# Will this change to a Trainium2 kernel pass its check?

The kernel runs 3 model parts in a row (pe, gru, lumina) on the 8 cores of one Trainium2 chip. It is written with Tile and Bass and kept as a source tree under src/, which a build step joins into one file. The check builds it, runs it in the instruction-level simulator with the race detector on, and compares the outputs with a reference. The source before the change passes.

## The change

~~~diff
--- a/src/common/rope.py
+++ b/src/common/rope.py
@@ -1,23 +1,27 @@
 from src.common.names import ALU, P
 class Tables:
-    def __init__(self, wide, banks):
-        self.wide, self.banks, self.turned, self.copied = wide, banks, {}, {}
-    def add(self, k, angles, out):
-        nc, sb, g = k.nc, k.sb, len(self.copied)
-        n, slot = angles.shape[1], 4 * (g % 2)
-        k.pool.after(k.pe, self.turned.get(g - 2))
-        for h in range(2):
-            src = angles.unsqueeze(3).broadcast_to([P, n, 32, 2])
-            spread = k.pool.mark(nc.gpsimd.tensor_copy(self.wide[:, slot : slot + n, h], src))
-        ps = sb.bank_bf(self.banks[g % 2])
+    def __init__(self, wide, bank):
+        self.wide, self.bank, self.turned, self.copied = wide, bank, 0, 0
+    def add(self, k, jobs):
+        nc, sb = k.nc, k.sb
+        k.pool.after(k.pe, self.turned)
+        for i, (angles, _) in enumerate(jobs):
+            n = angles.shape[1]
+            for h in range(2):
+                src = angles.unsqueeze(3).broadcast_to([P, n, 32, 2])
+                spread = k.pool.mark(nc.gpsimd.tensor_copy(self.wide[:, 4 * i : 4 * i + n, h], src))
         k.pe.after(k.pool, spread)
-        k.pe.after(k.act, self.copied.get(g - 2))
-        for t in range(n):
-            src = self.wide[:, slot + t].rearrange("p h i two -> p (h i two)")
-            inst = nc.tensor.transpose(ps[:, t * P : (t + 1) * P], src, sb.k_ident[:, :])
-        self.turned[g] = k.pe.mark(inst)
-        k.act.after(k.pe, self.turned[g])
-        self.copied[g] = k.act.mark(nc.scalar.copy(out, ps[:, 0 : n * P].rearrange("p (t c b) -> p t c b", c=8, b=16)))
+        k.pe.after(k.act, self.copied)
+        ps = sb.bank_bf(self.bank)
+        for i, (angles, _) in enumerate(jobs):
+            for t in range(angles.shape[1]):
+                src = self.wide[:, 4 * i + t].rearrange("p h i two -> p (h i two)")
+                inst = nc.tensor.transpose(ps[:, (4 * i + t) * P : (4 * i + t + 1) * P], src, sb.k_ident[:, :])
+        self.turned = k.pe.mark(inst)
+        k.act.after(k.pe, self.turned)
+        for i, (angles, out) in enumerate(jobs):
+            cols = ps[:, 4 * i * P : (4 * i + angles.shape[1]) * P]
+            self.copied = k.act.mark(nc.scalar.copy(out, cols.rearrange("p (t c b) -> p t c b", c=8, b=16)))
 class Turn:
     cos = sin = done = turned = None
 def rotate(k, raw, raw_mark, n, cos, sin, bank, bank_free, t1, t2, before, outs, adder):
--- a/src/lumina/enter.py
+++ b/src/lumina/enter.py
@@ -3,7 +3,7 @@
 from src.common.names import ALU, P
 from src.lumina import load, mod
 from src.lumina.config import EPS, KC, SHIFT_A, XC
-BANK_X, BANK_N, BANKS_ANGLES = 5, 6, (4, 7)
+BANK_X, BANK_N, BANK_ANGLES = 5, 6, 7
 def turn(k, rows, mark, bank, out, copier):
     ps = k.sb.bank_bf(bank)[:, 0 : XC * 32]
     k.pe.after(*mark)
@@ -43,10 +43,9 @@
     for line, mark in free:
         k.pe.after(line, mark)
     batch.done(k.pool)
-    tables = rope.Tables(sb.l_angx, BANKS_ANGLES)
-    for i, out in enumerate((sb.l_cosT, sb.l_sinT)):
-        tables.add(k, sb.l_angn[:, i], out[:, :].rearrange("p (c s b) -> p s c b", s=2, b=16))
-    return tables.copied[1]
+    angles = rope.Tables(sb.l_angx, BANK_ANGLES)
+    angles.add(k, [(sb.l_angn[:, i], out[:, :].rearrange("p (c s b) -> p s c b", s=2, b=16)) for i, out in enumerate((sb.l_cosT, sb.l_sinT))])
+    return angles.copied
 def blank(k):
     nc, sb = k.nc, k.sb
     nc.vector.memset(sb.l_qa[64:128, :, :], 0.0)
--- a/src/pe/first.py
+++ b/src/pe/first.py
@@ -3,6 +3,7 @@
 from src.pe.config import CHUNKS, TILES, columns
 LAST = {3: 0, 7: 1, 9: 2}
 ROTATE = {8: 0, 10: 1, 12: 2}
+ANGLES = {6: 0, 9: 1, 11: 2}
 IDLE = {1: 3, 2: 3, 3: 3, 7: 2, 9: 2}
 def blank(k):
     nc, sb = k.nc, k.sb
@@ -15,8 +16,7 @@
     p.blank = blank(k)
     tables.use(k, tables.GATES)
     loads.consts.done(k.pe)
-    jobs = [(sb.pe_angn[:, i, c[0] : c[0] + c[1]], columns(out, c)) for c in CHUNKS for i, out in enumerate((sb.pe_cosT, sb.pe_sinT))]
-    angles = rope.Tables(sb.pe_angx, (4, 5))
+    angles = rope.Tables(sb.pe_angx, project.BANK_SPARE)
     norm.stats(k, n, 0, loads.x[0])
     norm.rows(k, n, 0)
     norm.stats(k, n, 1, loads.x[1])
@@ -30,22 +30,23 @@
             norm.rows(k, n, t)
         if t - 1 < TILES:
             norm.scale(k, n, t - 1)
+            k.pe.after(k.act, angles.copied)
             norm.turn(k, n, t - 1, (0, 1), project.BANK_SPARE, IDLE.get(t - 1, 0))
         if t == 3:
             scaled, bias = project.fold(k, loads.qkv, loads.early)
-        if 5 <= t < 8:
+        i = ANGLES.get(t)
+        if i is not None:
             loads.angles.done(k.pool)
-            angles.add(k, *jobs[2 * t - 10])
-            angles.add(k, *jobs[2 * t - 9])
+            c = CHUNKS[i]
+            angles.add(k, [(sb.pe_angn[:, a, c[0] : c[0] + c[1]], columns(out, c)) for a, out in enumerate((sb.pe_cosT, sb.pe_sinT))])
         i = ROTATE.get(t)
         if i is not None:
-            k.pe.after(k.act, angles.copied[5])
-            project.turn(k, p, i, CHUNKS[i], angles.copied[5], k.dve if i == 2 else k.pool)
+            project.turn(k, p, i, CHUNKS[i], angles.copied, k.dve if i == 2 else k.pool)
             project.values(k, p, i, CHUNKS[i], marks[i][2], bias)
         i = LAST.get(t - 1)
         if i is not None:
             marks[i] = project.products(k, p, i, CHUNKS[i], [(k.act, n.copied[t - 1]), (k.dve, scaled)])
             project.raw(k, p, i, CHUNKS[i][3], marks[i])
-    k.norms, p.last = n, marks[2][2]
+    k.norms, p.last, p.angles = n, marks[2][2], angles.copied
     return p
 
--- a/src/pe/layer.py
+++ b/src/pe/layer.py
@@ -36,6 +36,7 @@
         k.stream.push(key, out, in_, [(k.dve, k.norms.rows[TILES - 1])])
     for key, out, in_ in lumina_load.mod_weights(k)[:1]:
         k.stream.push(key, out, in_, [(k.pe, projected.last)])
+    k.pe.after(k.act, projected.angles)
     k.cols = vectors.turn(k, loads.late, project.BANK_SPARE)
     silu = mod.condition(k, (k.pool, k.cols))
     s = attention.run(k, projected)
~~~

## Review

The change merges the cosine and sine table jobs into one call and moves both to a single bank. The diff also changes the order in the first layer loop. This reads src/pe/first.py: where do table additions, norm turns, projections and the spare bank stand in each step?

~~~text
$ cat -n src/pe/first.py | sed -n '1,60p'
1	from src.common import rope, tables
2	from src.pe import norm, project
3	from src.pe.config import CHUNKS, TILES, columns
4	LAST = {3: 0, 7: 1, 9: 2}
5	ROTATE = {8: 0, 10: 1, 12: 2}
6	IDLE = {1: 3, 2: 3, 3: 3, 7: 2, 9: 2}
7	def blank(k):
8	    nc, sb = k.nc, k.sb
9	    k.pool.chain(nc.gpsimd.memset(sb.pe_va[:, :, 64:192], 1.0))
10	    k.pool.chain(nc.gpsimd.memset(sb.pe_qa[64:128, :, :], 0.0))
11	    return k.pool.chain(nc.gpsimd.memset(sb.pe_ka[64:128, :, :], 1.0))
12	def run(k, loads):
13	    sb = k.sb
14	    n, p = norm.Norm(), project.Chunks()
15	    p.blank = blank(k)
16	    tables.use(k, tables.GATES)
17	    loads.consts.done(k.pe)
18	    jobs = [(sb.pe_angn[:, i, c[0] : c[0] + c[1]], columns(out, c)) for c in CHUNKS for i, out in enumerate((sb.pe_cosT, sb.pe_sinT))]
19	    angles = rope.Tables(sb.pe_angx, (4, 5))
20	    norm.stats(k, n, 0, loads.x[0])
21	    norm.rows(k, n, 0)
22	    norm.stats(k, n, 1, loads.x[1])
23	    norm.rows(k, n, 1)
24	    norm.scale(k, n, 0)
25	    norm.turn(k, n, 0, (0, 1), project.BANK_SPARE, 10)
26	    marks = {}
27	    for t in range(2, TILES + 3):
28	        if t < TILES:
29	            norm.stats(k, n, t, loads.x[t])
30	            norm.rows(k, n, t)
31	        if t - 1 < TILES:
32	            norm.scale(k, n, t - 1)
33	            norm.turn(k, n, t - 1, (0, 1), project.BANK_SPARE, IDLE.get(t - 1, 0))
34	        if t == 3:
35	            scaled, bias = project.fold(k, loads.qkv, loads.early)
36	        if 5 <= t < 8:
37	            loads.angles.done(k.pool)
38	            angles.add(k, *jobs[2 * t - 10])
39	            angles.add(k, *jobs[2 * t - 9])
40	        i = ROTATE.get(t)
41	        if i is not None:
42	            k.pe.after(k.act, angles.copied[5])
43	            project.turn(k, p, i, CHUNKS[i], angles.copied[5], k.dve if i == 2 else k.pool)
44	            project.values(k, p, i, CHUNKS[i], marks[i][2], bias)
45	        i = LAST.get(t - 1)
46	        if i is not None:
47	            marks[i] = project.products(k, p, i, CHUNKS[i], [(k.act, n.copied[t - 1]), (k.dve, scaled)])
48	            project.raw(k, p, i, CHUNKS[i][3], marks[i])
49	    k.norms, p.last = n, marks[2][2]
50	    return p
~~~

The diff names project.BANK_SPARE as the new bank of the first layer tables. Which lines of src/ name BANK_SPARE, BANKS_ANGLES, pe_angx, l_angx or the copied angles?

~~~text
$ grep -rnE 'BANK_SPARE|BANKS_ANGLES|BANK_ANGLES|_angx|_angn|angles|cosT|sinT|rope\.' src
src/pe/first.py:18:    jobs = [(sb.pe_angn[:, i, c[0] : c[0] + c[1]], columns(out, c)) for c in CHUNKS for i, out in enumerate((sb.pe_cosT, sb.pe_sinT))]
src/pe/first.py:19:    angles = rope.Tables(sb.pe_angx, (4, 5))
src/pe/first.py:25:    norm.turn(k, n, 0, (0, 1), project.BANK_SPARE, 10)
src/pe/first.py:33:            norm.turn(k, n, t - 1, (0, 1), project.BANK_SPARE, IDLE.get(t - 1, 0))
src/pe/first.py:37:            loads.angles.done(k.pool)
src/pe/first.py:38:            angles.add(k, *jobs[2 * t - 10])
src/pe/first.py:39:            angles.add(k, *jobs[2 * t - 9])
src/pe/first.py:42:            k.pe.after(k.act, angles.copied[5])
src/pe/first.py:43:            project.turn(k, p, i, CHUNKS[i], angles.copied[5], k.dve if i == 2 else k.pool)
src/pe/layer.py:14:        self.angles, self.own = Batch(tc, "angles"), Batch(tc, "own")
src/pe/layer.py:22:    load.angles(k, loads.angles)
src/pe/layer.py:39:    k.cols = vectors.turn(k, loads.late, project.BANK_SPARE)
src/pe/project.py:4:BANK_Q, BANK_K, BANKS_TURN, BANK_V, BANK_SPARE = 2, 3, (4, 5), 6, 7
src/pe/project.py:70:        s.turns[i, which] = rope.rotate(
src/pe/project.py:71:            k, sb.pe_qb[:, which, 0:n], (k.act, s.raw[i, which]), n, sb.pe_cosT[:, cols], sb.pe_sinT[:, cols], BANKS_TURN[which],
src/pe/plan.py:21:    ("pe_cosT", A0 + 44544, (P, 1280), BF, "start", "qkv"),
src/pe/plan.py:22:    ("pe_sinT", A0 + 47104, (P, 1280), BF, "start", "qkv"),
src/pe/plan.py:25:    ("pe_angn", A0 + 52224, (P, 2, 10, 32), BF, "start", "qkv"),
src/pe/plan.py:26:    ("pe_angx", W_DN + 43008, (P, 8, 2, 32, 2), BF, "start", "qkv"),
src/pe/load.py:7:def angles(k, batch):
src/pe/load.py:9:        batch.load(k.nc.scalar, k.sb.pe_angn[:, i], k.ins[name][:, :].rearrange("(t p) d -> p t d", p=128))
src/gru/steps.py:5:BANKS_A, BANKS_B, BANK_SPARE = (0, 1), (2, 3), 7
src/gru/steps.py:89:            warm(k, BANK_SPARE, 9)
src/schedule.py:26:        lumina.heads(k, early, beside.angles, x, y1)
src/common/rope.py:5:    def add(self, k, angles, out):
src/common/rope.py:7:        n, slot = angles.shape[1], 4 * (g % 2)
src/common/rope.py:10:            src = angles.unsqueeze(3).broadcast_to([P, n, 32, 2])
src/lumina/output.py:6:BANKS, BANK_SUM, BANKS_NORM, BANK_SPARE = (0, 1, 2, 6), 7, (3, 4), 5
src/lumina/output.py:25:    warm(k, BANK_SPARE, 20)
src/lumina/output.py:39:        lambda i: warm(k, BANK_SPARE, (4, 6)[i]),
src/lumina/output.py:44:    warm(k, BANK_SPARE, 16)
src/lumina/layer.py:4:BANK_SPARE = 7
src/lumina/layer.py:13:        self.k, self.batch, self.angles = k, enter.load_angles(k), None
src/lumina/layer.py:14:    def turn_angles(self, first):
src/lumina/layer.py:15:        self.angles = enter.tables(self.k, self.batch, first)
src/lumina/layer.py:16:        self.k.pe.after(self.k.act, self.angles)
src/lumina/layer.py:19:        return [lambda: free.extend(first()), lambda: self.turn_angles(free)]
src/lumina/layer.py:20:def heads(k, early, angles, x, y1):
src/lumina/layer.py:24:    warm(k, BANK_SPARE, 8)
src/lumina/layer.py:26:    turns, v = project.run(k, h, angles, ones)
(55 lines in all)
~~~

This reads src/pe/project.py: which waits guard the tables and the banks it uses?

~~~text
$ cat -n src/pe/project.py | sed -n '1,80p'
1	from src.common import rope
2	from src.common.names import ACT, ALU, P
3	from src.pe.config import CHUNKS, KC
4	BANK_Q, BANK_K, BANKS_TURN, BANK_V, BANK_SPARE = 2, 3, (4, 5), 6, 7
5	def fold(k, weights, early):
6	    nc, sb = k.nc, k.sb
7	    weights.done(k.pe)
8	    early.done(k.pe)
9	    ps, pv = sb.bank(BANK_Q), sb.bank(BANK_K)[:, 0:P]
10	    for i in range(2):
11	        for c in range(KC):
12	            nc.tensor.matmul(ps[:, i : i + 1], lhsT=sb.w_qkv[:, i, c], rhs=sb.v_ba[:, c : c + 1], start=(c == 0), stop=False)
13	        inst = nc.tensor.matmul(ps[:, i : i + 1], lhsT=sb.v_bqkv[:, i], rhs=sb.k_ones[0:1, 0:1], start=False, stop=True)
14	    qk = k.pe.mark(inst)
15	    for c in range(KC):
16	        nc.tensor.matmul(pv, lhsT=sb.v_ba[:, c : c + 1].broadcast_to([P, P]), rhs=sb.w_qkv[:, 2, c], start=(c == 0), stop=False)
17	    v = k.pe.mark(nc.tensor.matmul(pv, lhsT=sb.k_ones[0:1, :], rhs=sb.v_bqkv[:, 2], start=False, stop=True))
18	    early.done(k.dve)
19	    gains = k.dve.mark(nc.vector.tensor_copy(sb.v_gaf[:, :], sb.v_ga[:, :]))
20	    k.dve.after(k.pe, qk)
21	    nc.vector.tensor_copy(sb.v_cqk[:, :], ps[:, 0:2])
22	    k.act.after(k.pe, v)
23	    bias = k.act.mark(nc.scalar.copy(sb.pe_cvb[:, :], pv))
24	    k.dve.after(k.pe, v)
25	    k.dve.after(k.dve, gains)
26	    for c in range(KC):
27	        inst = nc.vector.tensor_scalar_mul(sb.w_qkv[:, :, c], sb.w_qkv[:, :, c], sb.v_gaf[:, c : c + 1])
28	    return k.dve.mark(inst), bias
29	class Chunks:
30	    def __init__(self):
31	        self.raw, self.turns, self.values = {}, {}, {}
32	def products(k, s, i, chunk, ready):
33	    nc, sb = k.nc, k.sb
34	    _, _, t0, n, _, _ = chunk
35	    for line, mark in ready:
36	        k.pe.after(line, mark)
37	    marks = []
38	    for which, bank in enumerate((BANK_Q, BANK_K)):
39	        ps = sb.bank(bank)[:, 0:n]
40	        k.pe.after(k.act, s.raw.get((i - 1, which)))
41	        for c in range(KC):
42	            inst = nc.tensor.matmul(ps, lhsT=sb.w_qkv[:, which, c], rhs=sb.pe_hT[:, c, t0 : t0 + n], start=(c == 0), stop=(c == KC - 1))
43	        marks.append(k.pe.mark(inst))
44	    ps = sb.bank(BANK_V)[:, 0:n]
45	    k.pe.after(k.dve, s.values.get(i - 1))
46	    for t in range(n // P):
47	        for c in range(KC):
48	            at = t0 + t * P
49	            inst = nc.tensor.matmul(ps[:, t * P : (t + 1) * P], lhsT=sb.pe_hT[:, c, at : at + P], rhs=sb.w_qkv[:, 2, c], start=(c == 0), stop=(c == KC - 1))
50	    marks.append(k.pe.mark(inst))
51	    return marks
52	def raw(k, s, i, n, marks):
53	    for which, bank in enumerate((BANK_Q, BANK_K)):
54	        k.act.after(k.pe, marks[which])
55	        before = s.turns.get((i - 1, which))
56	        if before:
57	            k.act.after(k.pool, before.cos)
58	        s.raw[i, which] = k.act.mark(
59	            k.nc.scalar.activation(out=k.sb.pe_qb[:, which, 0:n], in_=k.sb.bank(bank)[:, 0:n], func=ACT.Identity, bias=k.sb.v_cqk[:, which : which + 1], scale=1.0)
60	        )
61	def turn(k, s, i, chunk, tables, adder):
62	    sb = k.sb
63	    _, _, t0, n, _, _ = chunk
64	    cols = slice(t0, t0 + n)
65	    k.pool.after(k.act, tables)
66	    k.dve.after(k.act, tables)
67	    for which, dst in enumerate((sb.pe_qa, sb.pe_ka)):
68	        outs = [(slice(0, 64), dst[0:64, 0, cols]), (slice(64, 128), dst[0:64, 1, cols])]
69	        before = s.turns.get((i - 1, which))
70	        s.turns[i, which] = rope.rotate(
71	            k, sb.pe_qb[:, which, 0:n], (k.act, s.raw[i, which]), n, sb.pe_cosT[:, cols], sb.pe_sinT[:, cols], BANKS_TURN[which],
72	            (k.dve, before.sin if before else None), sb.pe_t1[:, which, 0:n], sb.pe_t2[:, which, 0:n], before, outs, adder,
73	        )
74	def values(k, s, i, chunk, mark, bias):
75	    nc, sb = k.nc, k.sb
76	    _, _, t0, n, _, _ = chunk
77	    ps = sb.bank(BANK_V)[:, 0:n].rearrange("p (t f) -> p t f", f=P)
78	    a, tiles = t0 // P, n // P
79	    k.dve.after(k.pe, mark)
80	    k.dve.after(k.act, bias)
~~~

first.py lines 25 and 33 pass BANK_SPARE, which is bank 7, into norm.turn. This reads src/pe/norm.py: what does norm.turn write in that bank and with which waits?

~~~text
$ cat -n src/pe/norm.py | sed -n '1,80p'
1	from src.common import consts
2	from src.common.warm import warm
3	from src.common.names import ALU, P
4	from src.pe.config import CHUNKS, EPS, KC
5	class Norm:
6	    def __init__(self):
7	        self.stats, self.roots, self.rows, self.turned, self.copied = {}, {}, {}, {}, {}
8	def stats(k, s, t, x_batch):
9	    nc, sb, slot = k.nc, k.sb, t % 3
10	    x = sb.pe_x[:, t]
11	    x_batch.done(k.dve)
12	    nc.vector.bn_stats(sb.v_st[:, slot, 0], x[:, 0:512])
13	    m = k.dve.mark(nc.vector.bn_stats(sb.v_st[:, slot, 1], x[:, 512:1024]))
14	    k.dve.after(k.dve, m)
15	    s.stats[t] = k.dve.mark(nc.vector.bn_aggr(sb.v_mv[:, slot], sb.v_st[:, slot].rearrange("p a b -> p (a b)")))
16	def rows(k, s, t):
17	    nc, sb, slot = k.nc, k.sb, t % 3
18	    rs = sb.v_rs[:, slot : slot + 1]
19	    k.pool.after(k.dve, s.stats[t])
20	    k.pool.chain(nc.gpsimd.tensor_scalar_add(rs, sb.v_mv[:, slot, 1:2], EPS))
21	    s.roots[t] = k.pool.mark(consts.inverse_root(k, rs, 1))
22	def scale(k, s, t):
23	    nc, sb, slot = k.nc, k.sb, t % 3
24	    k.dve.after(k.pool, s.roots[t])
25	    k.dve.after(k.dve, s.stats[t])
26	    k.dve.after(k.pe, s.turned.get(t - 4))
27	    s.rows[t] = k.dve.mark(
28	        nc.vector.tensor_scalar(out=sb.pe_hn[:, t % 4], in0=sb.pe_x[:, t], scalar1=sb.v_mv[:, slot, 0:1], scalar2=sb.v_rs[:, slot : slot + 1], op0=ALU.subtract, op1=ALU.mult)
29	    )
30	def turn(k, s, t, banks, spare, idle):
31	    nc, sb, bank = k.nc, k.sb, banks[t % 2]
32	    ps = sb.bank_bf(bank).rearrange("p (k t) -> p k t", k=KC)
33	    warm(k, spare, idle)
34	    k.pe.after(k.dve, s.rows[t])
35	    k.pe.after(k.act, s.copied.get(t - 2))
36	    for c in range(KC):
37	        inst = nc.tensor.transpose(ps[:, c], sb.pe_hn[:, t % 4, c:1024:KC], sb.k_ident[:, :])
38	    s.turned[t] = k.pe.mark(inst)
39	    first, blocks, at, n, _, _ = CHUNKS[min(t // 4, 2)]
40	    dst = sb.pe_hT[:, :, at : at + n].rearrange("p k (c i b) -> p k i c b", c=8, i=blocks)[:, :, t - first]
41	    k.act.after(k.pe, s.turned[t])
42	    s.copied[t] = k.act.mark(nc.scalar.copy(dst, ps.rearrange("p k (c b) -> p k c b", b=16)))
~~~

The new Tables starts its marks at the number 0, where the old get gave None. Which lines define after, mark, chain, done and bank_bf?

~~~text
$ grep -rnE 'def (after|mark|chain|done|bank_bf|bank|warm|load)\b|^class |CHUNKS *=|TILES *=' src
src/main.py:11:class Kern:
src/pe/norm.py:5:class Norm:
src/pe/config.py:5:TILES = TOKENS // P
src/pe/config.py:10:CHUNKS = ((0, 4, 0, 512, 64, 0), (4, 4, 512, 512, 64, 64), (8, 2, 1024, 256, 32, 128))
src/pe/layer.py:10:class Loads:
src/pe/project.py:29:class Chunks:
src/pe/plan.py:3:X_TILES = W_DN + 45056
src/pe/attention.py:9:class State:
src/gru/layer.py:16:class Entry:
src/gru/steps.py:7:class Steps:
src/common/warm.py:1:def warm(k, bank, count):
src/common/arena.py:16:class Arena:
src/common/arena.py:31:    def bank(self, first, count=1):
src/common/arena.py:33:    def bank_bf(self, first, count=1):
src/common/lines.py:1:class Line:
src/common/lines.py:7:    def mark(self, inst):
src/common/lines.py:11:    def chain(self, inst):
src/common/lines.py:15:    def after(self, line, value):
src/common/lines.py:19:class Batch:
src/common/lines.py:22:    def load(self, engine, out, in_):
src/common/lines.py:26:    def done(self, line):
src/common/stream.py:2:class Stream:
src/common/results.py:2:class Rows:
src/common/consts.py:19:def load(k, batch):
src/common/rope.py:2:class Tables:
src/common/rope.py:21:class Turn:
src/common/exchange.py:1:class Exchange:
src/common/softmax.py:2:class Pass:
src/build.py:43:class Module:
src/build.py:158:def load(name):
src/lumina/config.py:5:TILES = TOKENS // P
src/lumina/layer.py:11:class Beside:
~~~

The grep showed layer.py line 39 turning vectors in the spare bank. This reads src/pe/layer.py: what stands between the last table copy and later users of bank 7?

~~~text
$ cat -n src/pe/layer.py | sed -n '1,70p'
1	from src.common import consts, tables, vectors
2	from src.common.lines import Batch
3	from src.common.warm import warm
4	from src.gru import layer as gru_layer
5	from src.lumina import layer as lumina_layer
6	from src.lumina import load as lumina_load
7	from src.lumina import mod
8	from src.pe import attention, first, load, mlp, output, project
9	from src.pe.config import TILES
10	class Loads:
11	    def __init__(self, k):
12	        tc = k.tc
13	        self.early, self.late, self.consts, self.qkv = (Batch(tc, n) for n in ("early", "late", "consts", "qkv"))
14	        self.angles, self.own = Batch(tc, "angles"), Batch(tc, "own")
15	        self.x = [Batch(tc, f"x{t}") for t in range(TILES)]
16	def start(k):
17	    loads = Loads(k)
18	    load.x_tiles(k, loads.x)
19	    consts.load(k, loads.consts)
20	    load.projection_weights(k, loads.qkv)
21	    vectors.load_early(k, loads.early)
22	    load.angles(k, loads.angles)
23	    vectors.load_late(k, loads.late)
24	    return loads
25	def run(k):
26	    nc, sb = k.nc, k.sb
27	    loads = start(k)
28	    loads.x[TILES - 1].done(k.sp)
29	    for key, out, in_ in (*load.output_weights(k), *load.up_weights(k), *load.down_weights(k)[:4]):
30	        k.stream.push(key, out, in_)
31	    projected = first.run(k, loads)
32	    for which in range(2):
33	        k.sp.after(projected.turns[2, which].adder, projected.turns[2, which].done)
34	    load.own_rows(k, loads.own)
35	    for key, out, in_ in load.down_weights(k)[4:]:
36	        k.stream.push(key, out, in_, [(k.dve, k.norms.rows[TILES - 1])])
37	    for key, out, in_ in lumina_load.mod_weights(k)[:1]:
38	        k.stream.push(key, out, in_, [(k.pe, projected.last)])
39	    k.cols = vectors.turn(k, loads.late, project.BANK_SPARE)
40	    silu = mod.condition(k, (k.pool, k.cols))
41	    s = attention.run(k, projected)
42	    warm(k, 5, 12)
43	    x_mark = output.own_transposed(k, loads.own, (2, 3), (s.max_ring.read[s.max_ring.count - 1],) * 2)
44	    for key, out, in_ in lumina_load.mod_weights(k)[1:]:
45	        k.stream.push(key, out, in_, [(k.dve, x_mark)])
46	    def idle(i):
47	        if i == 0:
48	            k.pe.after(k.dve, s.divided[2, 1])
49	            k.mod = mod.columns(k, silu, 0, 9)
50	        else:
51	            warm(k, 6, 8)
52	            mod.send(k, k.mod)
53	    h2 = output.run(k, x_mark, s, idle)
54	    tables.use(k, tables.GELU)
55	    act, x2_mark = mlp.up(k, h2)
56	    tables.use(k, tables.GATES)
57	    for line in (k.act, k.dve):
58	        k.x.departed(line, k.x.sent)
59	    gru_layer.prefetch(k)
60	    lumina_layer.prefetch_early(k)
61	    entry = gru_layer.Entry(k, gru_layer.small_loads(k, [(k.pe, k.wo_done)]))
62	    return mlp.down(k, act, x2_mark, entry.chunk), entry
~~~

The diff also changes the Lumina tables. The grep showed lumina/layer.py making the tables through turn_angles. This reads that file: which engine waits follow the tables and which bank 7 users come after?

~~~text
$ cat -n src/lumina/layer.py | sed -n '1,60p'
1	from src.common import tables
2	from src.common.warm import warm
3	from src.lumina import attention, enter, load, mlp, mod, output, project
4	BANK_SPARE = 7
5	def prefetch_early(k):
6	    for key, out, in_ in load.projection_weights(k):
7	        k.stream.push(key, out, in_, [(k.pe, k.up_done[7])])
8	def prefetch_late(k):
9	    for key, out, in_ in load.mlp_weights(k):
10	        k.stream.push(key, out, in_, [(k.pe, k.down_done)])
11	class Beside:
12	    def __init__(self, k):
13	        self.k, self.batch, self.angles = k, enter.load_angles(k), None
14	    def turn_angles(self, first):
15	        self.angles = enter.tables(self.k, self.batch, first)
16	        self.k.pe.after(self.k.act, self.angles)
17	    def calls(self, first):
18	        free = []
19	        return [lambda: free.extend(first()), lambda: self.turn_angles(free)]
20	def heads(k, early, angles, x, y1):
21	    sb = k.sb
22	    y1.send(k, 0, 64, sb.g_y1[0:64, 0], (k.act, early()))
23	    ones = enter.blank(k)
24	    warm(k, BANK_SPARE, 8)
25	    h = enter.spread(k, mod.gains(k))
26	    turns, v = project.run(k, h, angles, ones)
27	    return output.partials(k, attention.run(k, turns, v))
28	def tail(k, x):
29	    x2 = output.finish(k, x)
30	    tables.use(k, tables.SILU)
31	    return mlp.run(k, x2, k.x.sent)
~~~

The lines read show warm running in bank 7 beside the tables, project.turn waiting for tables on pool and DVE, and layer.py lines 35 and 36 streaming down weights after norm rows. Hazards: bank 7 overlap, late reads of pe_angx under weight loads, initial marks. How do marks and waits in lines.py work?

~~~text
$ cat -n src/common/lines.py | sed -n '1,50p'
1	class Line:
2	    def __init__(self, tc, engine, name):
3	        self.e, self.name = engine, name
4	        self.sem = tc.alloc_semaphore(f"line_{name}")
5	        self.n = 0
6	        self.seen = {}
7	    def mark(self, inst):
8	        inst.then_inc(self.sem, 1)
9	        self.n += 1
10	        return self.n
11	    def chain(self, inst):
12	        value = self.mark(inst)
13	        self.after(self, value)
14	        return value
15	    def after(self, line, value):
16	        if value and self.seen.get(line.name, 0) < value:
17	            self.e.wait_ge(line.sem, value)
18	            self.seen[line.name] = value
19	class Batch:
20	    def __init__(self, tc, name):
21	        self.name, self.sem, self.n = name, tc.alloc_semaphore(f"batch_{name}"), 0
22	    def load(self, engine, out, in_):
23	        engine.dma_start(out=out, in_=in_).then_inc(self.sem, 16)
24	        self.n += 16
25	        return self
26	    def done(self, line):
27	        if line.seen.get(self.name, 0) < self.n:
28	            line.e.wait_ge(self.sem, self.n)
29	            line.seen[self.name] = self.n
~~~

The grep showed pe_angx at W_DN plus 43008 in src/pe/plan.py. This reads the plan: which tensors share those bytes and over which phases do they live?

~~~text
$ cat -n src/pe/plan.py | sed -n '1,70p'
1	from src.common.names import BF, F32, P
2	W_QKV, W_O, W_UP, W_DN, A0 = 4096, 10240, 26624, 92160, 157696
3	X_TILES = W_DN + 45056
4	DN_HEAD = 16
5	ROWS = (
6	    ("w_qkv", W_QKV, (P, 3, 8, P), BF, "start", "qkv"),
7	    ("w_o", W_O, (P, 8, 1024), BF, "start", "wo"),
8	    ("w_up", W_UP, (P, 8, 8, 512), BF, "start", "up"),
9	    ("w_dn", W_DN, (P, DN_HEAD, 1024), BF, "start", "down"),
10	    ("w_dn_tail", W_DN + DN_HEAD * 2048, (P, 32 - DN_HEAD, 1024), BF, "att", "down"),
11	    ("pe_x", X_TILES, (P, 10, 1024), BF, "start", "qkv"),
12	    ("pe_hT", A0, (P, 8, 1280), BF, "start", "qkv"),
13	    ("pe_hn", W_DN + 32768, (P, 4, 1024), BF, "start", "qkv"),
14	    ("pe_qb", A0 + 24576, (P, 2, 512), BF, "start", "qkv"),
15	    ("pe_t1", A0 + 26624, (P, 2, 512), BF, "start", "qkv"),
16	    ("pe_t2", W_DN + 40960, (P, 2, 512), BF, "start", "qkv"),
17	    ("pe_cvb", A0 + 28672, (P, P), F32, "start", "qkv"),
18	    ("pe_qa", A0 + 29184, (P, 2, 1280), BF, "start", "att"),
19	    ("pe_ka", A0 + 34304, (P, 2, 1280), BF, "start", "att"),
20	    ("pe_va", A0 + 39424, (P, 10, 256), BF, "start", "att"),
21	    ("pe_cosT", A0 + 44544, (P, 1280), BF, "start", "qkv"),
22	    ("pe_sinT", A0 + 47104, (P, 1280), BF, "start", "qkv"),
23	    ("pe_mixall", A0 + 49664, (P, 8, 160), BF, "start", "wo"),
24	    ("v_bqkv", A0 + 53504, (1, 3, P), BF, "start", "qkv"),
25	    ("pe_angn", A0 + 52224, (P, 2, 10, 32), BF, "start", "qkv"),
26	    ("pe_angx", W_DN + 43008, (P, 8, 2, 32, 2), BF, "start", "qkv"),
27	    ("pe_PT0", A0, (P, 10, 512), BF, "att", "att"),
28	    ("pe_PT1", A0 + 10240, (P, 10, 512), BF, "att", "att"),
29	    ("pe_m2", A0 + 20480, (P, 2, 4, 2), F32, "att", "att"),
30	    ("pe_m1", A0 + 20608, (P, 2, 4), F32, "att", "att"),
31	    ("pe_ln", A0 + 20672, (P, 512), F32, "att", "att"),
32	    ("pe_rl", A0 + 22720, (P, 512), F32, "att", "att"),
33	    ("pe_mix", A0 + 24768, (P, 8, 160), BF, "att", "wo"),
34	    ("pe_xo", A0 + 44544, (P, 2, 1024), BF, "att", "att"),
35	    ("pe_xT", A0 + 52224, (P, 8, 160), BF, "att", "wo"),
36	    ("pe_x2", A0, (P, 8, 160), F32, "wo", "down"),
37	    ("pe_x2b", A0 + 5120, (P, 8, 160), BF, "wo", "wo"),
38	    ("pe_c", A0 + 7680, (P, 8, 160), F32, "wo", "wo"),
39	    ("pe_sq", A0 + 12800, (P, 8, 160), BF, "wo", "wo"),
40	    ("pe_h2", A0 + 15360, (P, 8, 160), BF, "wo", "up"),
41	    ("pe_rstd", A0 + 17920, (P, 2, 160), F32, "wo", "wo"),
42	    ("pe_hid", A0 + 29184, (P, 32, 160), BF, "up", "down"),
43	    ("pe_y0", A0 + 19200, (P, 8, 160), BF, "down", "gru_out"),
44	    ("pe_y0n", A0 + 21760, (P, 2, 1024), BF, "down", "gru"),
45	)
~~~

The grep showed bank_bf in src/common/arena.py at line 33. How many columns does one bank hold, against the 1024 that the merged job uses?

~~~text
$ cat -n src/common/arena.py | sed -n '1,60p'
1	from src.common.names import BF, F32, P
2	FIRST, END = 16512, 229344
3	BANK = 512
4	STAGES = ("start", "qkv", "att", "wo", "up", "down", "gru", "gru_out", "l_in", "l_qkv", "l_att", "l_wo", "l_ff", "l_down", "end")
5	WIDTH = {BF: 2, F32: 4}
6	def row_bytes(shape, dtype):
7	    n = WIDTH[dtype]
8	    for d in shape[1:]:
9	        n *= d
10	    return n
11	def clash(a, b):
12	    (_, at_a, shape_a, type_a, from_a, to_a), (_, at_b, shape_b, type_b, from_b, to_b) = a, b
13	    bytes_meet = at_a < at_b + row_bytes(shape_b, type_b) and at_b < at_a + row_bytes(shape_a, type_a)
14	    stage = STAGES.index
15	    return bytes_meet and stage(from_a) <= stage(to_b) and stage(from_b) <= stage(to_a)
16	class Arena:
17	    def __init__(self, nc, rows):
18	        self.rows = list(rows)
19	        for i, a in enumerate(self.rows):
20	            assert a[1] % 32 == 0 and FIRST + a[1] + row_bytes(a[2], a[3]) <= END, a
21	            for b in self.rows[:i]:
22	                assert not clash(a, b), (a, b)
23	        self._whole = {}
24	        for name, at, shape, dtype, _, _ in self.rows:
25	            self._whole[name] = nc.alloc_sbuf_tensor_at(name, list(shape), dtype, offset=FIRST + at)
26	            setattr(self, name, self._whole[name])
27	        self._psum = nc.alloc_psum_tensor("psum_banks", [P, 8 * BANK], F32)
28	    def whole(self, names):
29	        shapes = {name: shape for name, _, shape, _, _, _ in self.rows}
30	        return [*(self._whole[n][tuple(slice(None) for _ in shapes[n])] for n in names), self._psum[:, :]]
31	    def bank(self, first, count=1):
32	        return self._psum[:, first * BANK : (first + count) * BANK]
33	    def bank_bf(self, first, count=1):
34	        return self.bank(first, count).bitcast(BF)
~~~

lines.py shows a zero mark makes no wait; arena.py gives 512 float words, so 1024 BF16 columns, per bank. On the Lumina side, Beside.calls receives first, and the grep showed beside.angles in src/schedule.py. In what order do the layers and these calls run there?

~~~text
$ cat -n src/schedule.py | sed -n '1,40p'
1	from src.common.results import Rows
2	from src.common.sections import passage, trunk
3	from src.gru import layer as gru
4	from src.lumina import enter, plan
5	from src.lumina import layer as lumina
6	from src.pe import layer as pe
7	from src.pe import mlp
8	def run(k):
9	    sb = k.sb
10	    y0, y1, y2 = Rows(k, "y0", 160, 1024), Rows(k, "y1", 96, 768), Rows(k, "y2", 32, 1536)
11	    with trunk(k, "trunk"):
12	        y, entry = pe.run(k)
13	        lumina.prefetch_late(k)
14	        beside = lumina.Beside(k)
15	        def rows_of_y0():
16	            wide, narrow = mlp.rows(k, y)
17	            y0.send(k, 0, 128, sb.pe_y0n[:, 0], (k.act, wide))
18	            y0.send(k, 128, 32, sb.pe_y0n[0:32, 1], (k.dve, narrow))
19	            return (k.act, wide), (k.dve, narrow)
20	        g, late, early = gru.run(k, entry, beside.calls(rows_of_y0))
21	        x = enter.norm_and_send(k, g, late, y0.pieces[-1])
22	        y1.send(k, 64, 32, sb.g_y1[0:32, 1], (k.act, late))
23	        y0.arrived(k, k.sp)
24	    y0.store(k, k.outs[0], 10, 0)
25	    with passage(k, "heads", plan.HEADS_USE, (y1.buf,)):
26	        lumina.heads(k, early, beside.angles, x, y1)
27	        y1.arrived(k, k.sp)
28	    y1.store(k, k.outs[1], 6, 0)
29	    with passage(k, "tail", plan.TAIL_USE, (y2.buf,)):
30	        rows = lumina.tail(k, x)
31	        y2.send(k, 0, 32, sb.l_yn[:, :], (k.act, rows))
32	        k.x.departed(k.pool, k.x.sent)
33	        y2.arrived(k, k.sp)
34	    y2.store(k, k.outs[2], 2, 0)
~~~

rows_of_y0 in schedule.py returns the two marks of mlp.rows, and the calls run it and then the tables. This reads src/pe/mlp.py: do the two returned marks cover the readers of banks 4 and 7?

~~~text
$ cat -n src/pe/mlp.py | sed -n '1,80p'
1	from src.common import vectors
2	from src.common.names import ACT, ALU, P
3	from src.pe.config import HIDDEN, KC, OWN
4	from src.pe.plan import DN_HEAD
5	HC = HIDDEN // P
6	BANKS = (0, 1, 2, 3, 6, 7, 4, 5)
7	BANKS_ROWS = (4, 7)
8	def up(k, ready):
9	    nc, sb = k.nc, k.sb
10	    act = {}
11	    for line, mark in ready:
12	        k.pe.after(line, mark)
13	    for j in range(HC):
14	        ps = sb.bank(BANKS[j % 8])[:, 0:OWN]
15	        if j % 4 == 0:
16	            k.stream.wait(k.pe, f"w_up{j // 4}")
17	        k.pe.after(k.act, act.get(j - 8))
18	        for c in range(KC):
19	            inst = nc.tensor.matmul(ps, lhsT=sb.w_up[:, j // 4, c, (j % 4) * P : (j % 4 + 1) * P], rhs=sb.pe_h2[:, c], start=(c == 0), stop=(c == KC - 1))
20	        k.act.after(k.pe, k.pe.mark(inst))
21	        act[j] = k.act.mark(nc.scalar.activation(out=sb.pe_hid[:, j], in_=ps, func=ACT.Gelu_apprx_tanh, bias=vectors.col(k, "pe_b_up", j), scale=1.0))
22	        if j % 4 == 3:
23	            k.up_done[j // 4] = k.pe.n
24	    bias = sb.v_bdls[:, :].unsqueeze(2).broadcast_to([P, KC, OWN])
25	    k.dve.after(*ready[0])
26	    return act, k.dve.mark(nc.vector.tensor_tensor(out=sb.pe_x2[:, :, :], in0=sb.pe_x2[:, :, :], in1=bias, op=ALU.add))
27	def down(k, act, x2_mark, follow):
28	    nc, sb = k.nc, k.sb
29	    y = {}
30	    for m in range(KC):
31	        ps = sb.bank(BANKS[m % 4])[:, 0:OWN]
32	        k.pe.after(k.act, act[24 + m % 4])
33	        k.pe.after(k.dve, y.get(m - 4))
34	        for j in range(HC):
35	            if m == 0:
36	                k.pe.after(k.act, act[j])
37	                if j % 4 == 0:
38	                    k.stream.wait(k.pe, f"w_dn{j // 4}")
39	            w = sb.w_dn[:, j] if j < DN_HEAD else sb.w_dn_tail[:, j - DN_HEAD]
40	            inst = nc.tensor.matmul(ps, lhsT=w[:, m * P : (m + 1) * P], rhs=sb.pe_hid[:, j], start=(j == 0), stop=(j == HC - 1))
41	        k.dve.after(k.pe, k.pe.mark(inst))
42	        k.dve.after(k.dve, x2_mark)
43	        y[m] = k.dve.mark(
44	            nc.vector.scalar_tensor_tensor(out=sb.pe_y0[:, m], in0=ps, scalar=vectors.col(k, "pe_ls_m", m), in1=sb.pe_x2[:, m], op0=ALU.mult, op1=ALU.add)
45	        )
46	        follow(m, y[m])
47	    k.down_done = k.pe.n
48	    return y
49	def rows(k, y):
50	    nc, sb = k.nc, k.sb
51	    a, b = sb.bank_bf(BANKS_ROWS[0]), sb.bank_bf(BANKS_ROWS[1])[0:32]
52	    for m in range(KC):
53	        k.pe.after(k.dve, y[m])
54	        nc.tensor.transpose(a[:, m * P : (m + 1) * P], sb.pe_y0[:, m, 0:P], sb.k_ident[:, :])
55	        inst = nc.tensor.transpose(b[:, m * P : (m + 1) * P], sb.pe_y0[:, m, P:OWN], sb.k_ident[:, :])
56	    turned = k.pe.mark(inst)
57	    k.act.after(k.pe, turned)
58	    k.dve.after(k.pe, turned)
59	    wide = k.act.mark(nc.scalar.copy(sb.pe_y0n[:, 0], a))
60	    return wide, k.dve.mark(nc.vector.tensor_copy(sb.pe_y0n[0:32, 1], b))
~~~

mlp.rows returns marks for both readers. Does the whole changed kernel build, run free of races and match the reference?

## Verdict

1. Cosine and sine of a group now share bank 7 and one round; first-layer rounds move to t = 6, 9, 11.
2. Space: arena.py lines 3 and 34 give 1024 BF16 columns. The jobs take at most 0-511 and 512-1023, and pe_angx has 8 slots.
3. Weightiest risk: warm (norm.py line 33) overwrites bank 7 before ACT copies it. PE now waits for angles.copied before each norm.turn in the loop; add waits for itself, and layer.py waits before vectors.turn. Zero marks occur only before the first round.
4. Reuse of pe_angx: pool waits for turned.
5. Tables: chunks 0, 1, 2 are copied at 6, 9, 11 and rotated at 8, 10, 12; project.py lines 65-66 wait, and column ranges are disjoint. Banks 4 and 5 no longer hold tables, so the dropped PE wait is not needed.
6. w_dn_tail covers pe_angx, pe_xo overlaps both tables (all of pe_cosT, part of pe_sinT): SP waits for both final turns (layer.py lines 32-33), which follow the last copy.
7. Banks 2, 3, 6 and pe_qb keep their waits in products, raw and values.
8. Lumina: mlp.rows returns both reader marks, awaited by PE; afterwards PE waits for the last copy before warm.
9. Waits point to marks emitted earlier, so no cycle was found. The placement of the first mod weights (layer.py line 37) was not read; their load also follows item 6's SP wait.

Forecast: passes.

## The check

~~~text
tile_stack_pe_gru_lumina.py: 44 modules, 1704 lines
Relative error of output 0 in the simulator: 2.944e-03
Relative error of output 1 in the simulator: 3.911e-03
Relative error of output 2 in the simulator: 4.379e-03
1 passed
~~~

## What the pass rests on

The changed kernel passes the check with output errors of 2.944e-03, 3.911e-03 and 4.379e-03. Does its safety rest on the new PE wait before norm.turn, which separates the ACT table copies from warm in bank 7?

The PE wait for angles.copied before norm.turn guards bank 7. The first round is added at t = 6. Without the wait, PE at t = 7 waits only for n.copied[4], which ACT marked before the table copies, and for a DVE mark. At t = 8 norm.turn calls warm with count 2 before its own waits, so the warm matmul writes bank 7 with nothing ordering it after the ACT copies of cosine and sine.

~~~diff
--- a/src/pe/first.py
+++ b/src/pe/first.py
@@ -30,7 +30,6 @@
             norm.rows(k, n, t)
         if t - 1 < TILES:
             norm.scale(k, n, t - 1)
-            k.pe.after(k.act, angles.copied)
             norm.turn(k, n, t - 1, (0, 1), project.BANK_SPARE, IDLE.get(t - 1, 0))
         if t == 3:
             scaled, bias = project.fold(k, loads.qkv, loads.early)
~~~

Likely a PSUM bank conflict: the race detector should raise PsumBankConflict on PSUM bank 7, between a PE matmul from src/common/warm.py line 4 and an ACT copy of the tables from src/common/rope.py.

~~~text
tile_stack_pe_gru_lumina.py: 44 modules, 1703 lines
E   concourse.bass_interp.WorkerRaceCondition: Worker process crashed during simulation: 1 (exit code 1), 2 (exit code 1), 3 (exit code 1), 4 (exit code 1), 5 (exit code 1), 6 (exit code 1), 7 (exit code 1), 8 (exit code 1)
E   Worker 1 raised bass_rust.PsumBankConflict: PSUM bank conflict (core 0): Activation READ(psum_banks) and the earlier PE WRITE(psum_banks) both use PSUM bank 7, partitions 0-31, and nothing orders them: the earlier instruction is PE instruction #160 and engine Activation is only synchronized with PE instructions through #150. Two engines may not access one 2048-byte PSUM bank within the same 32-partition quadrant at the same time, reads included and whether or not their bytes overlap (here partitions 0-127 on PE and 0-127 on Activation): the bank is one single-ported RAM per partition and the hardware does not arbitrate. On trn2 the NEFF runs to completion and NRT reports TRAINIUM_NC_ERROR_TYPE_PSUM_COLLISION (NRT_EXEC_COMPLETED_WITH_ERR, code 1004), a colliding read can return corrupted data and a colliding Activation or DVE write is mostly dropped; measured for every pairing of a PE write, an Activation read or write and a DVE read or write in one block, clean across quadrants and across banks. Order the two with a semaphore wait, or put them on different banks. (neuron-cc's sch
E   Prior Instruction I-613 :  PE Matmult out=[dt.float32@psum_banks_set+3584:[[4096, 128], [1, 512]]] in=[dt.bfloat16@timed_kernel/k_mats_101_set:[[512, 128], [1, 512]], dt.bfloat16@timed_kernel/k_mats_101_set:[[512, 128], [1, 128]]] start_tensor_calc=True stop_tensor_calc=True tile_size=(128, 128) tile_position=(0, 0)  layer=timed_kernel
E   Current Instruction I-575 : ACT TensorCopy wait:S[line_pe]>=12 out=[dt.bfloat16@timed_kernel/pe_cosT_131_set:[[1280, 128], [16, 4], [64, 8], [1, 16]]] in=[dt.bfloat16@psum_banks_set+7168:[[8192, 128], [1, 512]]]  update:S[line_act]++1 layer=timed_kernel
E   Prior WRITE AP: PhysicalAccessPattern(ap=[[4096, 128], [1, 512]], offset=3584, dtype=dt.float32, dynamic_ap_info=None, memref='psum_banks', memsetref='psum_banks_set', shape_register=None, bass_ap=None)
E   Current READ AP: PhysicalAccessPattern(ap=[[8192, 128], [1, 512]], offset=7168, dtype=dt.bfloat16, dynamic_ap_info=None, memref='psum_banks', memsetref='psum_banks_set', shape_register=None, bass_ap=None)
E   Prior Instruction Traceback:
E     File "test_sim_stack_pe_gru_lumina.py", line 1161, in test_tile_stack_pe_gru_lumina
E       _rtest()
E     File "test_sim_stack_pe_gru_lumina.py", line 867, in test_tile_stack_pe_gru_lumina
E       _ret = tile_stack_pe_gru_lumina_kernel(tc, ins, outs)
E     File "src/main.py:35, in tile_stack_pe_gru_lumina_kernel
E       schedule__run(k)
E     File "src/schedule.py:12, in schedule__run
E       y, entry = pe_layer__run(k)
E     File "src/pe/layer.py:31, in pe_layer__run
E       projected = pe_first__run(k, loads)
E     File "src/pe/first.py:33, in pe_first__run
E       pe_norm__turn(k, n, t - 1, (0, 1), pe_project__BANK_SPARE, pe_first__IDLE.get(t - 1, 0))
E     File "src/pe/norm.py:33, in pe_norm__turn
E       common_warm__warm(k, spare, idle)
E     File "src/common/warm.py:4, in common_warm__warm
E       k.nc.tensor.matmul(k.sb.bank(bank), lhsT=k.sb.k_ident[:, :], rhs=rhs, start=True, stop=True)
E   Current Instruction Traceback:
E     File "test_sim_stack_pe_gru_lumina.py", line 1161, in test_tile_stack_pe_gru_lumina
E       _rtest()
E     File "test_sim_stack_pe_gru_lumina.py", line 867, in test_tile_stack_pe_gru_lumina
E       _ret = tile_stack_pe_gru_lumina_kernel(tc, ins, outs)
E     File "src/main.py:35, in tile_stack_pe_gru_lumina_kernel
E       schedule__run(k)
E     File "src/schedule.py:12, in schedule__run
E       y, entry = pe_layer__run(k)
E     File "src/pe/layer.py:31, in pe_layer__run
E       projected = pe_first__run(k, loads)
E     File "src/pe/first.py:40, in pe_first__run
E       angles.add(k, [(sb.pe_angn[:, a, c[0] : c[0] + c[1]], pe_config__columns(out, c)) for a, out in enumerate((sb.pe_cosT, sb.pe_sinT))])
E     File "src/common/rope.py:24, in add
E       self.copied = k.act.mark(nc.scalar.copy(out, cols.rearrange("p (t c b) -> p t c b", c=8, b=16)))
E   (The other workers' errors are in this exception's `raised`, and on stderr.)
1 failed
~~~

## Why

In src/pe/first.py the first-layer tables and the warm matmuls of norm.turn share PSUM bank 7. The new k.pe.after(k.act, angles.copied) before norm.turn orders the warm matmuls at t = 8 after the ACT copies added at t = 6. With only that line removed, the run failed with PsumBankConflict on bank 7: the ACT copy into pe_cosT was synchronized with PE only through #150, and the conflicting warm matmul was #160. The runs do not isolate the other waits or the Lumina part. In these sources, first-layer tables and warm matmuls held on separate banks (4 and 5 against 7), and on shared bank 7 with the PE wait for the copies, while bank 7 shared without that wait failed.

Read before the verdict: src/pe/first.py:1-60, src/pe/project.py:1-80, src/pe/norm.py:1-80, src/pe/layer.py:1-70, src/lumina/layer.py:1-60, src/common/lines.py:1-50, src/pe/plan.py:1-70, src/common/arena.py:1-60, src/schedule.py:1-40, src/pe/mlp.py:1-80.
